# Will this change to a Trainium2 kernel pass its check?

The kernel runs 3 model parts in a row (tinystar, lstm, stablelm) on the 8 cores of one Trainium2 chip. It is written with Tile and Bass and kept as a source tree under src/, which a build step joins into one file. The check builds it, runs it in the instruction-level simulator with the race detector on, and compares the outputs with a reference. The source before the change passes.

## The change

~~~diff
--- a/src/common/stream.py
+++ b/src/common/stream.py
@@ -1,11 +1,28 @@
+import math
 from src.common.order import SYNC
 RING, DEPTH = 3, 3
 class Stream:
     def __init__(self, env):
-        self.env, self.count, self.gate = env, 0, None
+        self.env, self.count, self.gate, self.queue = env, 0, None, []
         self.ring = [[env.tc.alloc_semaphore(f"stream{i}_{j}") for j in range(DEPTH)] for i in range(RING)]
     def hold(self, inst):
         self.gate = inst
+    def later(self, loads):
+        self.queue.append(loads)
+    def pump(self, megabytes, after=None):
+        if after is not None:
+            self.hold(after)
+        while self.queue and megabytes > 0:
+            load = next(self.queue[0], None)
+            if load is None:
+                self.queue.pop(0)
+                continue
+            megabytes -= sum(math.prod(part.shape) for part, _, _ in load[1]) * 2e-6
+            self.issue([load])
+    def need(self, tiles, count):
+        while len(tiles) < count:
+            assert self.queue, "a load is missing from the queue"
+            self.pump(0.1)
     def issue(self, loads):
         for tile, parts in loads:
             pieces = [piece for part in parts for piece in cut(*part)]
--- a/src/lstm/layer.py
+++ b/src/lstm/layer.py
@@ -1,7 +1,7 @@
 from src.common.types import BF16, P
 from src.lstm import config as c
 from src.lstm.load import Weights, first_state
-from src.lstm.output import Slices, WholeBlock
+from src.lstm.output import Slices
 from src.lstm.step import Gates, advance
 class Lstm:
     def __init__(self, env, ins):
@@ -41,8 +41,6 @@
     def finish(self, i, gates):
         state = advance(self.env, gates, self.cell)
         self.env.exchange.gather(self.trail[:, :, i * c.SEQS : (i + 1) * c.SEQS], state[:])
-    def whole(self, j, banks):
-        return WholeBlock(self.env, self.w, j, banks)
     def slice_loads(self):
         self.slices = Slices(self.env, self.w)
         return self.slices.loads(self.ins, self.x)
--- a/src/lstm/load.py
+++ b/src/lstm/load.py
@@ -17,16 +17,11 @@
             out=self.pick[:], in_=self.pick[:], pattern=[[-1, 4], [0, c.PAIR]], compare_op=ALU.is_equal,
             fill=0.0, base=0, channel_multiplier=1,
         )
-        self.rows = arena.tile("l.rows", [1, c.HIDDEN], BF16)
-        nc.gpsimd.dma_start(out=self.rows[:], in_=self.ins["lstm_b_o"].rearrange("(n p) -> n p", n=1))
     def gate_loads(self):
         self.w_back = self.env.arena.tile("l.wback", [P, c.KB, 4, P], BF16)
         self.w_in = self.env.arena.tile("l.win", [P, c.KB, 4, P], BF16)
         for t, name in ((self.w_back, "lstm_w_back"), (self.w_in, "lstm_w_in")):
             yield t, [(t[:, :, i, :], blocks(self.ins[name][:, self.gate_cols(gate)]), 1) for i, gate in enumerate(c.GATES)]
-    def out_loads(self):
-        self.w_o = self.env.arena.tile("l.wo", [P, c.KB, c.HIDDEN], BF16)
-        yield self.w_o, [(self.w_o[:], blocks(self.ins["lstm_w_o"]), 8)]
 def first_state(env, ins):
     nc, arena, eye = env.nc, env.arena, env.consts.ident[0 : c.SEQS, 0 : c.SEQS]
     raw = arena.tile("l.h0raw", [c.SEQS, c.HIDDEN], BF16)
--- a/src/lstm/output.py
+++ b/src/lstm/output.py
@@ -1,36 +1,14 @@
 from src.common.stream import blocks
 from src.common.types import BF16, F32, P
 from src.lstm import config as c
-def add_x(env, out, x, j, k, source=None):
+def add_x(env, out, x, j):
     for n in range(2):
         half, slot = divmod(c.SKIP + 2 * j + n, c.SLOTS)
-        src = source[:, half, slot, :] if source is not None else x[half][:, slot, k % c.X_BLOCKS, :]
         rows = slice(n * c.CHUNK, (n + 1) * c.CHUNK)
-        env.nc.tensor.matmul(out[rows], lhsT=src, rhs=env.consts.ident[:], start=False, stop=True, skip_group_check=True)
-class WholeBlock:
-    def __init__(self, env, w, j, banks):
-        self.env, self.w, self.j = env, w, j
-        self.acc = [env.arena.bank(b, [P, 512], F32, "rows") for b in banks]
-    def residual(self, x):
-        for half, acc in enumerate(self.acc):
-            cols = slice(half * 512, (half + 1) * 512)
-            self.env.nc.tensor.matmul(acc[:], lhsT=self.env.consts.ones[0:1, :], rhs=self.w.rows[0:1, cols], start=True, stop=True)
-            for k in range(4):
-                add_x(self.env, acc[:, k * P : (k + 1) * P], x, self.j, 4 * half + k)
-    def trail(self, half, blocks, trail):
-        cols = slice(half * 512, (half + 1) * 512)
-        for k in blocks:
-            rows = trail[:, k, self.j * P : (self.j + 1) * P]
-            self.env.nc.tensor.matmul(self.acc[half][:], lhsT=rows, rhs=self.w.w_o[:, k, cols], start=False, stop=True, skip_group_check=True)
-    def store(self, half, out):
-        cols = slice(half * 512, (half + 1) * 512)
-        if half:
-            self.env.nc.scalar.copy(out[:, cols], self.acc[half][:])
-        else:
-            self.env.nc.vector.tensor_copy(out[:, cols], self.acc[half][:])
+        env.nc.tensor.matmul(out[rows], lhsT=x[:, half, slot, :], rhs=env.consts.ident[:], start=False, stop=True, skip_group_check=True)
 class Slices:
     def __init__(self, env, w):
-        self.env, self.w = env, w
+        self.env, self.w, self.there = env, w, []
     def loads(self, ins, x):
         env, at = self.env, self.env.ds(self.env.pid * P, P)
         self.w_o = env.arena.tile("l.wos", [P, c.KB, P], BF16)
@@ -39,12 +17,14 @@
         yield self.row, [(self.row[:], ins["lstm_b_o"][at].rearrange("(n p) -> n p", n=1), 1)]
         self.x = env.arena.tile("l.slice", [P, 2, c.SLOTS, c.CHUNK], BF16)
         mine = [half[:, :, env.ds(env.pid % c.X_BLOCKS, 1), :].rearrange("p r one t -> p r (one t)") for half in x]
+        self.there.append(self.x)
         yield self.x, [(self.x[:, i], src, 1) for i, src in enumerate(mine)]
     def block(self, j, trail, bank):
         env, nc = self.env, self.env.nc
+        env.stream.need(self.there, 1)
         acc = env.arena.bank(bank, [P, P], F32, "slice")
         nc.tensor.matmul(acc[:], lhsT=env.consts.ones[0:1, :], rhs=self.row[:], start=True, stop=True)
-        add_x(env, acc[:], None, j, 0, source=self.x)
+        add_x(env, acc[:], self.x, j)
         for k in range(c.KB):
             rows = trail[:, k, j * P : (j + 1) * P]
             nc.tensor.matmul(acc[:], lhsT=rows, rhs=self.w_o[:, k, :], start=False, stop=True, skip_group_check=True)
--- a/src/lstm/plan.py
+++ b/src/lstm/plan.py
@@ -5,8 +5,6 @@
     return [
         Region("l.win", c.KB * 512 * 2, "t1.att", "values"),
         Region("l.wback", c.KB * 512 * 2, "t1.att", "values"),
-        Region("l.wo", c.KB * c.HIDDEN * 2, "t1.att", "early"),
-        Region("l.rows", c.HIDDEN * 2, "begin", "early"),
         Region("l.gates", 128 * 2, "begin", "values"),
         Region("l.pick", 4 * c.PAIR * 2, "begin", "values"),
         Region("l.h0raw", c.HIDDEN * 2, "begin", "begin"),
@@ -17,9 +15,10 @@
         Region("l.x0", x, "t1.up", "early"),
         Region("l.x1", x, "t1.up", "values"),
         Region("l.trail", c.KB * c.ROWS * 2, "t1.up", "end"),
-        Region("l.slice", 2 * c.SLOTS * c.CHUNK * 2, "early", "end"),
+        Region("l.slice", 2 * c.SLOTS * c.CHUNK * 2, "hand", "end"),
+        Region("l.mine", 128 * 2, "hand", "early"),
         Region("l.part", 5 * 128 * 2, "values", "end"),
-        Region("l.wos", c.KB * 128 * 2, "early", "end"),
+        Region("l.wos", c.KB * 128 * 2, "hand", "end"),
         Region("l.bos", 128 * 2, "begin", "end"),
     ]
 
--- a/src/lstm/step.py
+++ b/src/lstm/step.py
@@ -26,7 +26,7 @@
         cols = slice((i % 2) * c.SEQS, (i % 2 + 1) * c.SEQS)
         for g in range(4):
             for k in range(c.KB):
-                self.add(self.acc[g // 2][:, g % 2, cols], self.w.w_back[:, k, g, :], state(k))
+                self.last = self.add(self.acc[g // 2][:, g % 2, cols], self.w.w_back[:, k, g, :], state(k))
         return [acc[:, :, cols] for acc in self.acc]
 def advance(env, gates, cell):
     nc = env.nc
--- a/src/schedule.py
+++ b/src/schedule.py
@@ -1,4 +1,5 @@
 from contextlib import ExitStack
+from itertools import islice
 from src.common import consts
 from src.common.arena import Arena
 from src.common.env import Env
@@ -15,6 +16,7 @@
 from src.tinystar import plan as tinystar_plan
 from src.tinystar.layer import TinyStar
 STAGES = ["begin", "t0.att", "t0.up", "t0.down", "t1.att", "t1.up", "t1.down", "hand", "early", "qkv", "scores", "values", "end"]
+WINDOW = 1.1
 STATE = 5.9
 def regions():
     return consts.regions() + tinystar_plan.regions() + lstm_plan.regions() + stablelm_plan.regions()
@@ -43,14 +45,15 @@
     stable.begin()
     stream.issue(w[1].up_loads())
     tiny.mlp_up(0)
-    stream.issue(w[1].down_loads())
+    down = w[1].down_loads()
+    stream.issue(islice(down, 3))
     tiny.mlp_down(0)
     stream.hold(tiny.project(1))
+    stream.issue(down)
     stream.issue(lstm.w.gate_loads())
-    stream.issue(lstm.w.out_loads())
     stream.issue(stable.keys.loads("t1.att"))
     tiny.attend(1)
-    env.exchange.open(lstm.shared() + stable.shared() + homes, 15)
+    env.exchange.open(lstm.shared() + stable.shared() + homes, 16)
     stream.issue(stable.keys.loads("t1.up"))
     tiny.mlp_up(1)
     stream.issue(stable.keys.loads("t1.down"))
@@ -59,32 +62,27 @@
     nc, rows = env.nc, tiny.result()
     weave = Weave(env, 7)
     part = env.arena.tile("l.part", [P, 5, P], BF16)
-    def store_x(x):
-        nc.scalar.dma_start(out=outs[1][0:P, :], in_=x[:, 0:1024])
     def recurrence():
         lstm.open_pair(0)
         gates = lstm.recur(0)
         nc.scalar.preload_act_table_set("exp_and_others")
         yield 3.0
         yield Wait(6.5)
-        env.stream.hold(lstm.drive(steps=1, first=0))
-        for loads in (stable.keys.loads("hand"), stable.w.qkv_loads(), lstm.slice_loads()):
-            env.stream.issue(loads)
+        here = lstm.drive(steps=1, first=0)
+        env.stream.pump(WINDOW, after=here)
         lstm.finish(0, gates)
         yield 2.5
         lstm.drive(steps=1, first=1)
         yield 2.5
         yield Wait(3.4)
         for i in range(1, lstm_config.STEPS):
-            lstm.finish(i, lstm.recur(i))
+            gates = lstm.recur(i)
+            env.stream.pump(WINDOW if i + 1 < lstm_config.STEPS else 1e9, after=lstm.gates.last)
+            lstm.finish(i, gates)
             yield 1.8
             wait = STATE
             if i == 1:
-                nc.scalar.dma_start(out=y0[:, 0, :], in_=rows[:])
-                env.exchange.to_first(y0, rows[:])
-                block = lstm.whole(0, (4, 5))
-                block.residual(lstm.x)
-                weave.add(1, stablelm(block), STATE)
+                weave.add(1, stablelm(), STATE)
             if i == 6:
                 weave.add(2, others(), STATE + 1.5)
             if i % 2 and i + 1 < lstm_config.STEPS:
@@ -94,23 +92,34 @@
                 wait -= 3.2
             yield Wait(wait)
         yield from row_slices(env, lstm, part, y1, range(5, 6))
-    def stablelm(block):
-        yield from stable.start(block, store_x, lstm.trail)
+    def stablelm():
+        mine = env.arena.tile("l.mine", [P, P], BF16)
+        nc.vector.tensor_copy(mine[:], lstm.slice_block(0, 4)[:])
+        env.exchange.gather(stable.x[:].rearrange("b (r n) -> b r n", r=8), mine[:])
+        yield 1.0
+        yield Wait(5.5)
+        nc.scalar.dma_start(out=outs[1][0:P, :], in_=stable.x[:])
+        yield from stable.start()
         for _ in keys:
             pass
         yield from stable.attention()
         yield from stable.finish(outs[2])
     def others():
+        nc.scalar.dma_start(out=y0[:, 0, :], in_=rows[:])
+        env.exchange.to_first(y0, rows[:])
         yield from row_slices(env, lstm, part, y1, range(1, 5))
         store_tokens(env, y0, outs[0])
         store_rows(env, y1, outs[1], 1, 5)
     with by_hand(env.tc):
         lstm.take(rows)
         stable.open()
+        for loads in (stable.keys.loads("hand"), stable.w.qkv_loads(), lstm.slice_loads(), stable.value_loads("hand")):
+            env.stream.later(loads)
         keys = stable.keys.turn()
         weave.add(0, recurrence())
         weave.add(3, keys)
         weave.run()
+        env.stream.pump(1e9)
         store_rows(env, y1, outs[1], 5, 6)
 def row_slices(env, lstm, part, home, blocks):
     for j in blocks:
--- a/src/stablelm/config.py
+++ b/src/stablelm/config.py
@@ -9,6 +9,6 @@
 RES = 4
 PIECES = 16
 PER = SEQS // PIECES
-KEYS_BY = (("t1.att", 3), ("t1.up", 7), ("t1.down", 12), ("hand", 16))
-VALUES_BY = (("qkv", 3), ("scores", 14), ("values", 16))
+KEYS_BY = (("t1.att", 6), ("t1.up", 9), ("t1.down", 12), ("hand", 16))
+VALUES_BY = (("hand", 4), ("scores", 14), ("values", 16))
 
--- a/src/stablelm/layer.py
+++ b/src/stablelm/layer.py
@@ -10,35 +10,28 @@
         self.keys, self.values = Keys(env, ins["stablelm_k_past"]), []
     def shared(self):
         self.all = self.env.arena.tile("s.all", [P, 8, 2, c.SEQS], BF16)
-        return [self.all[:], self.ys]
+        self.x = self.env.arena.tile("s.x", [P, c.HALF], BF16)
+        return [self.all[:], self.ys, self.x[:]]
     def begin(self):
         self.w.biases()
     def open(self):
         self.qz = self.env.arena.tile("s.qz", [P, c.HEADS, 2, c.SEQS], BF16)
         self.env.nc.gpsimd.memset(self.qz[:], 0.0)
-    def start(self, block, store_x, trail):
-        env, nc, w = self.env, self.env.nc, self.w
-        x = env.arena.tile("s.x", [P, c.WIDTH], BF16)
-        for half in range(2):
-            for k in range(0, 8, 4):
-                block.trail(half, range(k, k + 4), trail)
-                yield 1.1
-            block.store(half, x)
-        store_x(x)
-        env.stream.issue(self.value_loads("qkv"))
-        nc.gpsimd.tensor_copy(x[:, c.HALF :], x[:, 0 : c.HALF])
+    def start(self):
+        env, nc, w, x = self.env, self.env.nc, self.w, self.x
         self.res = env.arena.tile("s.res", [P, c.SHARD], BF16)
-        nc.scalar.dma_start(out=self.res[:], in_=x[:, env.ds(env.pid * c.SHARD, c.SHARD)])
+        nc.scalar.dma_start(out=self.res[:], in_=x[:, env.ds(env.pid % 4 * c.SHARD, c.SHARD)])
         hat = qkv.norm_rows(env, x)
         yield Wait(5.0)
         h = qkv.norm_turned(env, w, hat)
         yield 0.5
         yield Wait(2.4)
+        env.stream.need(w.qkv, 4)
         qk, self.val = yield from qkv.project(env, w, h)
         qkv.rotate(env, w, qk)
         dup = qkv.double_queries(env, qk)
         self.snew = qkv.new_scores(env, qk)
-        env.stream.issue(self.value_loads("scores"))
+        env.stream.later(self.value_loads("scores"))
         yield Wait(2.4)
         qkv.turn_queries(env, dup, self.qz)
         yield 0.4
@@ -48,8 +41,8 @@
         sc = yield from attend.scores(env, self.qz, self.keys.pieces)
         pz = env.arena.tile("s.pz", [P, 2, c.HEADS, 2, c.SEQS], BF16)
         nc.gpsimd.memset(pz[:], 0.0)
-        env.stream.issue(self.value_loads("values"))
-        env.stream.issue(w.out_loads())
+        env.stream.later(self.value_loads("values"))
+        env.stream.later(w.out_loads())
         yield Wait(0.8)
         s = attend.turn_scores(env, sc)
         yield 1.1
@@ -59,15 +52,17 @@
         half = attend.new_values(env, pnew, self.val)
         yield 1.6
         yield Wait(1.4)
+        env.stream.need(self.values, c.PIECES)
         accs = yield from attend.products(env, self.values, pz)
         mix = attend.combine(env, accs, half)
         env.exchange.gather(self.all[:].rearrange("p r k b -> p r (k b)"), mix[:].rearrange("p k b -> p (k b)"))
         yield Wait(7.5)
     def finish(self, out):
         env, nc = self.env, self.env.nc
+        env.stream.need(self.w.o, 1)
         acc = env.arena.bank(5, [P, c.SHARD], F32, "y")
         for k in range(c.KB):
-            nc.tensor.matmul(acc[:], lhsT=self.all[:, k // 2, k % 2, :], rhs=self.w.o[:, k, :], start=k == 0, stop=k == c.KB - 1)
+            nc.tensor.matmul(acc[:], lhsT=self.all[:, k // 2, k % 2, :], rhs=self.w.o[0][:, k, :], start=k == 0, stop=k == c.KB - 1)
         y = env.arena.tile("s.y", [P, c.SHARD], BF16)
         nc.vector.tensor_add(y[:], acc[:], self.res[:])
         yield 2.5
--- a/src/stablelm/load.py
+++ b/src/stablelm/load.py
@@ -3,7 +3,7 @@
 from src.stablelm import config as c
 class Weights:
     def __init__(self, env, ins):
-        self.env, self.ins = env, ins
+        self.env, self.ins, self.qkv, self.o = env, ins, [], []
     def biases(self):
         nc, arena, ins = self.env.nc, self.env.arena, self.ins
         self.rows = arena.tile("s.rows", [1, 3, c.SHARD], BF16)
@@ -24,11 +24,15 @@
         self.turn = arena.tile("s.turn", [P, 2, c.TURN], F32)
         nc.vector.tensor_copy(self.turn[:], spread[:])
     def qkv_loads(self):
-        self.qkv = self.env.arena.tile("s.wqkv", [P, c.KB, 3, c.SHARD], BF16)
-        yield self.qkv, [(self.qkv[:, :, i, :], blocks(self.ins[f"stablelm_w_{n}"]), 4) for i, n in enumerate("qkv")]
+        for q in range(4):
+            t = self.env.arena.tile(f"s.wqkv{q}", [P, c.KB // 4, 3, c.SHARD], BF16)
+            rows = slice(q * c.WIDTH // 4, (q + 1) * c.WIDTH // 4)
+            self.qkv.append(t)
+            yield t, [(t[:, :, i, :], blocks(self.ins[f"stablelm_w_{n}"][rows]), 1) for i, n in enumerate("qkv")]
     def out_loads(self):
-        self.o = self.env.arena.tile("s.wo", [P, c.KB, c.SHARD], BF16)
-        yield self.o, [(self.o[:], blocks(self.ins["stablelm_w_o"]), 4)]
+        t = self.env.arena.tile("s.wo", [P, c.KB, c.SHARD], BF16)
+        self.o.append(t)
+        yield t, [(t[:], blocks(self.ins["stablelm_w_o"]), 4)]
 def cache_piece(env, past, name, i):
     tile = env.arena.tile(name, [P, c.PER, 256], BF16)
     rows = past[i * c.PER : (i + 1) * c.PER].rearrange("b h s e -> b (h s e)").rearrange("b (p f) -> p b f", p=P)
@@ -46,6 +50,7 @@
     def turn(self):
         env, nc, turns = self.env, self.env.nc, 0
         for i in range(c.PIECES):
+            env.stream.need(self.pieces, i + 1)
             for n in range(0, c.PER, 4):
                 turned = env.arena.bank(self.BANKS[turns % 2], [P, 4, 256], BF16, "kt")
                 part = self.pieces[i][:, n : n + 4, :]
--- a/src/stablelm/plan.py
+++ b/src/stablelm/plan.py
@@ -3,13 +3,12 @@
 def regions():
     piece = c.PER * 256 * 2
     out = [
-        Region("s.wqkv", c.KB * 3 * c.SHARD * 2, "hand", "qkv"),
         Region("s.wo", c.KB * c.SHARD * 2, "values", "end"),
         Region("s.rows", 3 * c.SHARD * 2, "begin", "qkv"),
         Region("s.stack", 128 * 2, "begin", "begin"),
         Region("s.cols", 32 * 4, "begin", "qkv"),
         Region("s.turn", 2 * c.TURN * 4, "begin", "qkv"),
-        Region("s.x", c.WIDTH * 2, "early", "end"),
+        Region("s.x", c.HALF * 2, "t1.up", "end"),
         Region("s.hat", c.HALF * 2, "qkv", "qkv"),
         Region("s.h", c.KB * c.SEQS * 2, "qkv", "qkv"),
         Region("s.qk", 2 * c.SHARD * 4, "qkv", "qkv"),
@@ -31,6 +30,7 @@
         Region("s.y", c.SHARD * 2, "values", "end"),
         Region("s.res", c.SHARD * 2, "qkv", "end"),
     ]
+    out += [Region(f"s.wqkv{q}", c.KB // 4 * 3 * c.SHARD * 2, "hand", "qkv") for q in range(4)]
     since = lambda table, i: next(stage for stage, n in table if i < n)
     out += [Region(f"s.k{i}", piece, since(c.KEYS_BY, i), "scores") for i in range(c.PIECES)]
     out += [Region(f"s.v{i}", piece, since(c.VALUES_BY, i), "values") for i in range(c.PIECES)]
--- a/src/stablelm/qkv.py
+++ b/src/stablelm/qkv.py
@@ -25,7 +25,7 @@
         acc = arena.bank(bank, [P, n, c.SHARD], F32, "qkv")
         nc.tensor.matmul(acc[:], lhsT=env.consts.ones[0:1, :], rhs=w.rows[:, part, :], start=True, stop=False)
         for k in range(c.KB):
-            nc.tensor.matmul(acc[:], lhsT=h[:, k, :], rhs=w.qkv[:, k, part, :], start=False, stop=k == c.KB - 1)
+            nc.tensor.matmul(acc[:], lhsT=h[:, k, :], rhs=w.qkv[k // 4][:, k % 4, part, :], start=False, stop=k == c.KB - 1)
             if k % 4 == 3:
                 yield 0.55 * n
         flat = acc[:].rearrange("b i n -> b (i n)")
~~~

## Review

The diff moves loads into a queue, moves s.x into the shared set and changes the stages of many regions. The first question is what src/schedule.py does before the change: the order of loads, the exchange opening with count 15, and where row_slices, Weave and lstm.slice_block stand.

~~~text
$ cat -n src/schedule.py | sed -n '1,80p'
1	from contextlib import ExitStack
2	from src.common import consts
3	from src.common.arena import Arena
4	from src.common.env import Env
5	from src.common.exchange import Exchange
6	from src.common.order import by_hand
7	from src.common.stream import Stream
8	from src.common.types import BF16, P
9	from src.common.weave import Wait, Weave
10	from src.lstm import config as lstm_config
11	from src.lstm import plan as lstm_plan
12	from src.lstm.layer import Lstm
13	from src.stablelm import plan as stablelm_plan
14	from src.stablelm.layer import StableLm
15	from src.tinystar import plan as tinystar_plan
16	from src.tinystar.layer import TinyStar
17	STAGES = ["begin", "t0.att", "t0.up", "t0.down", "t1.att", "t1.up", "t1.down", "hand", "early", "qkv", "scores", "values", "end"]
18	STATE = 5.9
19	def regions():
20	    return consts.regions() + tinystar_plan.regions() + lstm_plan.regions() + stablelm_plan.regions()
21	def run(tc, ins, outs):
22	    with ExitStack() as stack:
23	        env = Env(tc, stack, Arena(tc, stack, regions(), STAGES))
24	        env.consts = consts.Consts(env.arena)
25	        env.stream = Stream(env)
26	        tiny, lstm, stable = TinyStar(env, ins), Lstm(env, ins), StableLm(env, ins)
27	        y0 = tc.nc.dram_tensor("y0_rows", [P, 8, 768], BF16)[:, :, :]
28	        y1 = tc.nc.dram_tensor("y1_parts", [P, 8, 5 * P], BF16)[:, :, :]
29	        env.exchange = Exchange(env)
30	        env.exchange.open(tiny.shared(), 2)
31	        tokens(env, tiny, lstm, stable, ins, [y0, y1])
32	        steps(env, tiny, lstm, stable, y0, y1, outs)
33	        env.exchange.close()
34	def tokens(env, tiny, lstm, stable, ins, homes):
35	    w, stream = tiny.w, env.stream
36	    tiny.begin(ins)
37	    stream.issue(w[0].query_loads())
38	    stream.hold(tiny.project(0))
39	    for loads in (w[0].out_loads, w[0].up_loads, w[0].down_loads, w[1].query_loads, w[1].out_loads):
40	        stream.issue(loads())
41	    tiny.attend(0)
42	    lstm.begin()
43	    stable.begin()
44	    stream.issue(w[1].up_loads())
45	    tiny.mlp_up(0)
46	    stream.issue(w[1].down_loads())
47	    tiny.mlp_down(0)
48	    stream.hold(tiny.project(1))
49	    stream.issue(lstm.w.gate_loads())
50	    stream.issue(lstm.w.out_loads())
51	    stream.issue(stable.keys.loads("t1.att"))
52	    tiny.attend(1)
53	    env.exchange.open(lstm.shared() + stable.shared() + homes, 15)
54	    stream.issue(stable.keys.loads("t1.up"))
55	    tiny.mlp_up(1)
56	    stream.issue(stable.keys.loads("t1.down"))
57	    tiny.mlp_down(1)
58	def steps(env, tiny, lstm, stable, y0, y1, outs):
59	    nc, rows = env.nc, tiny.result()
60	    weave = Weave(env, 7)
61	    part = env.arena.tile("l.part", [P, 5, P], BF16)
62	    def store_x(x):
63	        nc.scalar.dma_start(out=outs[1][0:P, :], in_=x[:, 0:1024])
64	    def recurrence():
65	        lstm.open_pair(0)
66	        gates = lstm.recur(0)
67	        nc.scalar.preload_act_table_set("exp_and_others")
68	        yield 3.0
69	        yield Wait(6.5)
70	        env.stream.hold(lstm.drive(steps=1, first=0))
71	        for loads in (stable.keys.loads("hand"), stable.w.qkv_loads(), lstm.slice_loads()):
72	            env.stream.issue(loads)
73	        lstm.finish(0, gates)
74	        yield 2.5
75	        lstm.drive(steps=1, first=1)
76	        yield 2.5
77	        yield Wait(3.4)
78	        for i in range(1, lstm_config.STEPS):
79	            lstm.finish(i, lstm.recur(i))
80	            yield 1.8
~~~

The diff changes several Region lines, so memory sharing is at stake. This look asks for the list of Region lines in src/, with the first and last stage of each.

~~~text
$ grep -rnE 'Region\(|Region:|class |alloc_semaphore|wait_ge|then_inc|\.hold\(|\.gate' src
src/tinystar/layer.py:20:class TinyStar:
src/tinystar/plan.py:5:        Region("t.x", c.WIDTH * 4, "begin", "t1.down"),
src/tinystar/plan.py:6:        Region("t.xin", c.WIDTH * 2, "begin", "t0.att"),
src/tinystar/plan.py:7:        Region("t.hat", c.WIDTH * 2, "begin", "t1.up"),
src/tinystar/plan.py:8:        Region("t.h", c.WIDTH * 2, "begin", "t1.up"),
src/tinystar/plan.py:9:        Region("t.q", c.HEADS * 128 * 2, "begin", "t1.att"),
src/tinystar/plan.py:10:        Region("t.own", 2 * 128 * 2, "begin", "t1.att"),
src/tinystar/plan.py:11:        Region("t.v", 10 * 128 * 2, "begin", "t1.att"),
src/tinystar/plan.py:12:        Region("t.mix", c.WIDTH * 2, "begin", "t1.att"),
src/tinystar/plan.py:13:        Region("t.hid", c.HIDDEN * 2, "t0.up", "t1.down"),
src/tinystar/plan.py:14:        Region("t.which", 16 * 64 * 4, "begin", "begin"),
src/tinystar/plan.py:15:        Region("t.inv0", 2048, "begin", "t1.att"),
src/tinystar/plan.py:16:        Region("t.inv1", 2048, "begin", "t1.att"),
src/tinystar/plan.py:17:        Region("t.tri", 2 * 64 * 2, "begin", "t1.att"),
src/tinystar/plan.py:18:        Region("t.kv", 8 * 128 * 2, "begin", "t1.att"),
src/tinystar/plan.py:19:        Region("t.raw0", 8 * 256 * 2, "begin", "t0.att"),
src/tinystar/plan.py:20:        Region("t.raw1", 8 * 256 * 2, "begin", "t1.att"),
src/tinystar/plan.py:21:        Region("t.rows", c.LAYERS * c.WIDTH * 2, "begin", "t1.down"),
src/tinystar/plan.py:22:        Region("t.cols0", 128 * 4, "begin", "t1.down"),
src/tinystar/plan.py:23:        Region("t.cols1", 128 * 4, "begin", "t1.down"),
src/tinystar/plan.py:24:        Region("t.stack0", 128 * 2, "begin", "begin"),
src/tinystar/plan.py:25:        Region("t.stack1", 128 * 2, "begin", "begin"),
src/tinystar/plan.py:26:        Region("t.out", c.WIDTH * 2, "hand", "early"),
src/tinystar/plan.py:28:    out += [Region(f"t.p{i}", 1024, "begin", "t1.att") for i in range(6)]
src/tinystar/plan.py:34:            Region(f"t.wq{l}", c.KB * c.WIDTH * 2, *att[l]),
src/tinystar/plan.py:35:            Region(f"t.wkv{l}", c.KB * 2 * c.HEAD * 2, *att[l]),
src/tinystar/plan.py:36:            Region(f"t.wo{l}", c.KB * c.WIDTH * 2, *att[l]),
src/tinystar/plan.py:38:        out += [Region(f"t.wup{l}.{i}", c.HIDDEN * 2, *up[l]) for i in range(c.PIECES)]
src/tinystar/plan.py:39:        out += [Region(f"t.wdown{l}.{i}", c.DOWN_BLOCKS * c.WIDTH * 2, *down[l]) for i in range(c.PIECES)]
src/tinystar/attend.py:18:class Attention:
src/tinystar/load.py:13:class Biases:
src/tinystar/load.py:43:class Weights:
src/schedule.py:38:    stream.hold(tiny.project(0))
src/schedule.py:48:    stream.hold(tiny.project(1))
src/schedule.py:49:    stream.issue(lstm.w.gate_loads())
src/schedule.py:70:        env.stream.hold(lstm.drive(steps=1, first=0))
src/common/arena.py:8:class Region:
src/common/arena.py:40:class Arena:
src/common/stream.py:3:class Stream:
src/common/stream.py:5:        self.env, self.count, self.gate = env, 0, None
(122 lines in all)
~~~

src/schedule.py showed the exchange opening at line 53 with count 15. src/tinystar/plan.py line 26 gives t.out the stages hand to early, while the diff moves reads of rows into others(), added at i equal to 6. How does src/common/arena.py place regions, and what orders a tile after the older holder of the same bytes?

~~~text
$ cat -n src/common/arena.py | sed -n '1,80p'
1	import random
2	from dataclasses import dataclass
3	from src.common.types import BANK_BYTES
4	SBUF_BYTES = 186 * 1024
5	ALIGN = 64
6	TRIES = 20000
7	@dataclass(frozen=True)
8	class Region:
9	    name: str
10	    bytes: int
11	    first: str
12	    last: str
13	def first_fit(order):
14	    placed, where = [], {}
15	    for name, size, first, last in order:
16	        offset = 0
17	        for lo, hi in sorted((o, o + s) for o, s, b, e in placed if b <= last and first <= e):
18	            if offset + size <= lo:
19	                break
20	            offset = max(offset, hi)
21	        placed.append((offset, size, first, last))
22	        where[name] = offset
23	    return where, max(o + s for o, s, _, _ in placed)
24	def layout(regions, stages, limit):
25	    at = {s: n for n, s in enumerate(stages)}
26	    order = [(r.name, -(-r.bytes // ALIGN) * ALIGN, at[r.first], at[r.last]) for r in regions]
27	    assert len({r[0] for r in order}) == len(order), "arena: a region is listed twice"
28	    order.sort(key=lambda r: (-r[3], r[2], -r[1]))
29	    where, high = first_fit(order)
30	    rand = random.Random(0)
31	    for _ in range(TRIES):
32	        if high <= limit:
33	            return where
34	        other = order[:]
35	        other.insert(rand.randrange(len(other)), other.pop(rand.randrange(len(other))))
36	        there, top = first_fit(other)
37	        if top <= high:
38	            order, where, high = other, there, top
39	    raise ValueError(f"arena: the plan needs {high} bytes, {limit} are there")
40	class Arena:
41	    def __init__(self, tc, stack, regions, stages):
42	        self.tc, self.nc = tc, tc.nc
43	        self.regions = {r.name: r for r in regions}
44	        self.where = layout(regions, stages, SBUF_BYTES)
45	        self.sbuf = stack.enter_context(tc.sbuf_pool(name="arena", bufs=1))
46	        self.psum = stack.enter_context(tc.psum_pool(name="banks", bufs=1))
47	    def tile(self, name, shape, dtype):
48	        size = dtype_bytes(dtype)
49	        for n in shape[1:]:
50	            size *= n
51	        assert size <= self.regions[name].bytes, f"{name}: {size} bytes asked, {self.regions[name].bytes} planned"
52	        return self.sbuf.tile(list(shape), dtype, name=name.replace(".", "_"), tag=name, offset=self.where[name])
53	    def bank(self, first, shape, dtype, name="acc"):
54	        return self.psum.tile(list(shape), dtype, name=f"{name}_b{first}", tag=f"bank{first}", offset=first * BANK_BYTES)
55	def dtype_bytes(dtype):
56	    return {"bfloat16": 2, "float32": 4, "int32": 4, "uint32": 4}[str(dtype).split(".")[-1]]
~~~

The question of load order in src/schedule.py was answered up to line 80. This look asks how stream.py lines 9 onward issue a load: which queue, which semaphore of the ring, and how the gate instruction is waited on.

~~~text
$ cat -n src/common/stream.py | sed -n '1,60p'
1	from src.common.order import SYNC
2	RING, DEPTH = 3, 3
3	class Stream:
4	    def __init__(self, env):
5	        self.env, self.count, self.gate = env, 0, None
6	        self.ring = [[env.tc.alloc_semaphore(f"stream{i}_{j}") for j in range(DEPTH)] for i in range(RING)]
7	    def hold(self, inst):
8	        self.gate = inst
9	    def issue(self, loads):
10	        for tile, parts in loads:
11	            pieces = [piece for part in parts for piece in cut(*part)]
12	            sems = self.ring[self.count % RING][: len(pieces)]
13	            self.count += 1
14	            done = {(sem, 16 * len(pieces[i::DEPTH])): [tile] for i, sem in enumerate(sems)}
15	            with self.env.tc.tile_critical(done=done):
16	                if self.gate is not None:
17	                    self.env.tc.add_manual_dep(self.env.tc.active_crit_inst, self.gate.ins.name, SYNC, reason="stream hold")
18	                    self.gate = None
19	                for n, (out, source) in enumerate(pieces):
20	                    if n >= DEPTH:
21	                        self.env.nc.sync.wait_ge(sems[n % DEPTH], 16 * (n // DEPTH))
22	                    self.env.nc.sync.dma_start(out=out, in_=source).then_inc(sems[n % DEPTH], 16)
23	def cut(part, source, cuts):
24	    size = part.shape[1] // cuts
25	    return [(part[:, i * size : (i + 1) * size], source[:, i * size : (i + 1) * size]) for i in range(cuts)]
26	def blocks(source):
27	    return source.rearrange("(k p) n -> p k n", p=128)
~~~

The exchange is opened with 16 in place of 15 because the diff gathers into stable.x as well. This look asks what the count means in src/common/exchange.py, and how gather, to_first and close use semaphores.

~~~text
$ cat -n src/common/exchange.py | sed -n '1,80p'
1	from contextlib import ExitStack
2	from concourse import mybir
3	from concourse.replica_groups import get_cc_xor_peer_info
4	from src.common.types import CORES
5	ARMS = 128
6	class Exchange:
7	    def __init__(self, env):
8	        self.env, self.tc, self.phase = env, env.tc, ExitStack()
9	    def open(self, outs, sems):
10	        self.close()
11	        self.cc = self.phase.enter_context(self.tc.collective(replica_groups=[list(range(CORES))], shared_outs=outs, sems=sems))
12	        self.free = list(self.cc.sems)
13	    def close(self):
14	        self.phase.close()
15	    def gather(self, out, src, pattern="R p f -> S p R f"):
16	        sem = self.free.pop(0)
17	        inc = self.cc.remote_dma_broadcast_einops(out, src, remote_sem=sem, repeat=pattern)
18	        self.cc.wait_inc(sem, inc, acquire=[out])
19	    def store(self, out, src):
20	        self.env.nc.sync.dma_start(out=out, in_=src, cond=self.env.pid == 0)
21	    def to_first(self, out, src):
22	        sem = self.free.pop(0)
23	        for arm in self.tc.SwitchCoreId([mybir.EngineType.Pool], n=ARMS):
24	            rank = arm.logical % CORES
25	            if rank:
26	                peer = get_cc_xor_peer_info(arm.logical, rank)
27	                self.cc.remote_dma(
28	                    out[:, rank], src, remote_sem=sem, pid=peer.peer_pid, routing_id=peer.peer_routing_id,
29	                    dma_engine_mask=peer.peer_dma_mask,
30	                )
31	            else:
32	                masks = [get_cc_xor_peer_info(arm.logical + r, r).peer_dma_mask for r in range(1, CORES)]
33	                self.cc.wait_inc(sem, sum(m.bit_count() for m in masks), acquire=[out])
~~~

src/common/arena.py line 17 lets regions share bytes once their stages are disjoint, and lines 47 to 52 name a fixed offset. src/common/exchange.py lines 13 to 23 take one semaphore for each gather or to_first. The open hazard is t.out, planned to early. What are all s. regions and their stages in src/stablelm/plan.py?

~~~text
$ cat -n src/stablelm/plan.py | sed -n '1,40p'
1	from src.common.arena import Region
2	from src.stablelm import config as c
3	def regions():
4	    piece = c.PER * 256 * 2
5	    out = [
6	        Region("s.wqkv", c.KB * 3 * c.SHARD * 2, "hand", "qkv"),
7	        Region("s.wo", c.KB * c.SHARD * 2, "values", "end"),
8	        Region("s.rows", 3 * c.SHARD * 2, "begin", "qkv"),
9	        Region("s.stack", 128 * 2, "begin", "begin"),
10	        Region("s.cols", 32 * 4, "begin", "qkv"),
11	        Region("s.turn", 2 * c.TURN * 4, "begin", "qkv"),
12	        Region("s.x", c.WIDTH * 2, "early", "end"),
13	        Region("s.hat", c.HALF * 2, "qkv", "qkv"),
14	        Region("s.h", c.KB * c.SEQS * 2, "qkv", "qkv"),
15	        Region("s.qk", 2 * c.SHARD * 4, "qkv", "qkv"),
16	        Region("s.prod", c.SHARD * 4, "qkv", "qkv"),
17	        Region("s.by0", 2 * 128 * 4, "qkv", "qkv"),
18	        Region("s.by1", 2 * 128 * 4, "qkv", "qkv"),
19	        Region("s.val", c.SHARD * 4, "qkv", "values"),
20	        Region("s.qdup", 2 * c.SHARD * 2, "qkv", "qkv"),
21	        Region("s.qz", c.SEQS * 8 * 2, "hand", "scores"),
22	        Region("s.pz", c.SEQS * 16 * 2, "scores", "values"),
23	        Region("s.sc", c.RES * c.SEQS * 4, "scores", "scores"),
24	        Region("s.e", c.RES * c.SEQS * 4, "scores", "values"),
25	        Region("s.p", c.RES * c.SEQS * 2, "scores", "values"),
26	        Region("s.new", c.SHARD * 4, "values", "values"),
27	        Region("s.half", c.HEADS * c.SEQS * 4, "values", "values"),
28	        Region("s.odd", c.HEADS * c.SEQS * 4, "values", "values"),
29	        Region("s.mix", 2 * c.SEQS * 2, "values", "values"),
30	        Region("s.all", 16 * c.SEQS * 2, "t1.up", "end"),
31	        Region("s.y", c.SHARD * 2, "values", "end"),
32	        Region("s.res", c.SHARD * 2, "qkv", "end"),
33	    ]
34	    since = lambda table, i: next(stage for stage, n in table if i < n)
35	    out += [Region(f"s.k{i}", piece, since(c.KEYS_BY, i), "scores") for i in range(c.PIECES)]
36	    out += [Region(f"s.v{i}", piece, since(c.VALUES_BY, i), "values") for i in range(c.PIECES)]
37	    return out
~~~

The lines of the arena show that tiles go through sbuf_pool with an offset and a tag. What does the library in lib/concourse do when a tile is taken at an offset that overlaps an older tile, and when an older tile is read after that?

~~~text
$ grep -rnE 'offset=.*tile|released|overlap|stale|use.after|free_tile|is_released' docs
(library or docs, not printed)
~~~

src/tinystar/plan.py line 26 places t.out from hand to early, and src/schedule.py line 59 takes rows from tiny.result(). Does tiny.result in src/tinystar/layer.py hand out the t.out tile, and which engine writes it?

~~~text
$ cat -n src/tinystar/layer.py | sed -n '30,90p'
30	    def shared(self):
31	        return [raw[:] for raw in self.raw]
32	    def begin(self, ins):
33	        env = self.env
34	        self.x = load_tokens(env, ins["tinystar_x"])
35	        env.biases = Biases(env, ins)
36	        self.seen = load_steps(env)
37	    def project(self, l):
38	        env, w, x, q, own, raw = self.env, self.w[l], self.x, self.q, self.own, self.raw[l]
39	        with by_hand(env.tc):
40	            keep_warm(env, 2, 12)
41	            h = norm(env, x, w, "g_a", "b_a", between=None if l else lambda: (env.biases.turn(0), keep_warm(env, 2, 6)))
42	            keys_values(env, w, h, own)
43	            env.exchange.gather(raw[:].rearrange("e r two t -> e r (two t)"), own[0 : c.HEAD].rearrange("e two t -> e (two t)"))
44	            queries(env, w, h, q)
45	            if l:
46	                env.nc.gpsimd.memset(q[c.PEAK_ROW : c.PEAK_ROW + 1], 0.0)
47	            else:
48	                self.first_rows()
49	                env.biases.turn(1)
50	            env.nc.scalar.preload_act_table_set("natural_log_exp_and_others")
51	            self.mixed = env.arena.tile("t.mix", [P, c.KB, P], BF16)
52	            self.att = Attention(env, q, self.kv, own, self.masks, self.v, self.mixed)
53	            for g in range(c.GROUPS):
54	                self.att.peak_own(g)
55	            keep_warm(env, 6, 10)
56	            for half in range(2):
57	                there = env.nc.vector.tensor_copy(self.kv[0 : c.HEAD, 0, half], raw[:, :, 0, half * c.CHUNK : (half + 1) * c.CHUNK])
58	            turn_values(env, raw, own, self.v)
59	        return there
60	    def first_rows(self):
61	        env = self.env
62	        self.masks = triangles(env)
63	        query_rows(env, self.q, self.seen)
64	        key_rows(env, self.kv, self.own)
65	        env.nc.gpsimd.memset(self.v[:, :, c.HEAD :], 1.0)
66	    def attend(self, l):
67	        env, w = self.env, self.w[l]
68	        with by_hand(env.tc):
69	            self.att.run()
70	            add_product(env, self.x, lambda b: self.mixed[:, b, :], lambda b, cols: w.o[:, b, cols], c.KB, env.biases.row("b_o", l))
71	    def mlp_up(self, l):
72	        env, w = self.env, self.w[l]
73	        with by_hand(env.tc):
74	            keep_warm(env, 5, 16)
75	            h = norm(env, self.x, w, "g_m", "b_m")
76	            env.nc.scalar.preload_act_table_set("gelu_apprx_tanh_and_others")
77	            self.hid = env.arena.tile("t.hid", [P, c.HB, P], BF16)
78	            up(env, w, h, self.hid)
79	    def mlp_down(self, l):
80	        with by_hand(self.env.tc):
81	            down(self.env, self.w[l], self.hid, self.x)
82	    def result(self):
83	        out = self.env.arena.tile("t.out", [P, c.WIDTH], BF16)
84	        self.env.nc.vector.tensor_copy(out[:, 0:384], self.x[:, 0:384])
85	        self.env.nc.scalar.copy(out[:, 384:], self.x[:, 384:])
86	        return out
~~~

src/schedule.py lines 1 to 80 were read; the steps function goes on. This look asks how weave orders parts.

~~~text
$ cat -n src/common/weave.py | sed -n '1,60p'
1	from dataclasses import dataclass
2	from src.common.order import keep_warm
3	WARM_US, WARM_MOST = 0.3, 12
4	@dataclass(frozen=True)
5	class Wait:
6	    us: float
7	@dataclass
8	class Lane:
9	    chain: object
10	    rank: int
11	    ready: float
12	class Weave:
13	    def __init__(self, env, warm_bank):
14	        self.env, self.warm_bank, self.now, self.lanes = env, warm_bank, 0.0, []
15	    def add(self, rank, chain, after=0.0):
16	        self.lanes.append(Lane(chain, rank, self.now + after))
17	        self.lanes.sort(key=lambda lane: lane.rank)
18	    def run(self):
19	        while self.lanes:
20	            lane = next((lane for lane in self.lanes if lane.ready <= self.now + 1e-6), None)
21	            if lane is None:
22	                self.idle(min(lane.ready for lane in self.lanes))
23	                continue
24	            cost = next(lane.chain, None)
25	            if cost is None:
26	                self.lanes.remove(lane)
27	            elif isinstance(cost, Wait):
28	                lane.ready = self.now + cost.us
29	            else:
30	                self.now += cost
31	                lane.ready = self.now
32	    def idle(self, until):
33	        count = int((until - self.now) / WARM_US) - 1
34	        if count > 0:
35	            keep_warm(self.env, self.warm_bank, min(count, WARM_MOST))
36	        self.now = until
~~~

src/tinystar/layer.py lines 82 to 86 write t.out from the vector and scalar engines and return it. src/stablelm/plan.py shows s.hat, s.h and others starting at qkv, after t.out is planned to end. What sizes, constants and remaining regions decide whether first_fit gives bytes of t.out to a tile taken before others runs?

~~~text
$ grep -rnE '^(SEQS|CHUNK|WIDTH|HIDDEN|HEADS|KB|SHARD|HALF|TURN|PAIR|SLOTS|SKIP|ROWS|STEPS|X_BLOCKS|PER|RES|HEAD|LAYERS|[A-Z_]+, [A-Z_, ]+) = |Region\(f?"[^ts]|^    x = ' src
src/tinystar/config.py:2:LAYERS = 2
src/tinystar/config.py:3:TOKENS, WIDTH, HEADS, HEAD, HIDDEN = 1024, 768, 12, 64, 3072
src/tinystar/config.py:6:CHUNK = 64
src/tinystar/config.py:8:KB = WIDTH // P
src/tinystar/config.py:14:MASK_ROW, PEAK_ROW = 64, 96
src/tinystar/attend.py:3:LO, HI = slice(0, c.CHUNK), slice(c.CHUNK, P)
src/tinystar/attend.py:5:PEAK_BANKS, SCORE_BANKS, SUM_BANKS, ROW_BANK = (0, 1), (2, 3, 4), (5, 6), 7
src/tinystar/load.py:10:    x = arena.tile("t.x", [P, c.WIDTH], F32)
src/common/stream.py:2:RING, DEPTH = 3, 3
src/common/weave.py:3:WARM_US, WARM_MOST = 0.3, 12
src/common/consts.py:6:        Region("const.ident", P * 2, "begin", "end"),
src/common/consts.py:7:        Region("const.ident32", P * 4, "begin", "end"),
src/common/consts.py:8:        Region("const.ones", P * 2, "begin", "end"),
src/common/consts.py:9:        Region("const.power", 4, "begin", "end"),
src/common/consts.py:10:        Region("const.wide", BANK_F32 * 2, "begin", "end"),
src/lstm/config.py:2:STEPS, SEQS, HIDDEN = 8, 96, 1024
src/lstm/config.py:3:ROWS = STEPS * SEQS
src/lstm/config.py:4:PAIR = 2 * SEQS
src/lstm/config.py:5:KB = HIDDEN // P
src/lstm/config.py:6:X_BLOCKS = 6
src/lstm/config.py:7:CHUNK, SLOTS = 64, 8
src/lstm/config.py:8:SKIP = 4
src/lstm/plan.py:4:    x = c.SLOTS * c.X_BLOCKS * c.CHUNK * 2
src/lstm/plan.py:6:        Region("l.win", c.KB * 512 * 2, "t1.att", "values"),
src/lstm/plan.py:7:        Region("l.wback", c.KB * 512 * 2, "t1.att", "values"),
src/lstm/plan.py:8:        Region("l.wo", c.KB * c.HIDDEN * 2, "t1.att", "early"),
src/lstm/plan.py:9:        Region("l.rows", c.HIDDEN * 2, "begin", "early"),
src/lstm/plan.py:10:        Region("l.gates", 128 * 2, "begin", "values"),
src/lstm/plan.py:11:        Region("l.pick", 4 * c.PAIR * 2, "begin", "values"),
src/lstm/plan.py:12:        Region("l.h0raw", c.HIDDEN * 2, "begin", "begin"),
src/lstm/plan.py:13:        Region("l.h0", c.KB * c.SEQS * 2, "begin", "early"),
src/lstm/plan.py:14:        Region("l.c0raw", 128 * 2, "begin", "begin"),
src/lstm/plan.py:15:        Region("l.cell", c.SEQS * 4, "begin", "end"),
src/lstm/plan.py:16:        Region("l.xown", 2 * c.X_BLOCKS * c.CHUNK * 2, "hand", "hand"),
src/lstm/plan.py:17:        Region("l.x0", x, "t1.up", "early"),
src/lstm/plan.py:18:        Region("l.x1", x, "t1.up", "values"),
src/lstm/plan.py:19:        Region("l.trail", c.KB * c.ROWS * 2, "t1.up", "end"),
src/lstm/plan.py:20:        Region("l.slice", 2 * c.SLOTS * c.CHUNK * 2, "early", "end"),
src/lstm/plan.py:21:        Region("l.part", 5 * 128 * 2, "values", "end"),
src/lstm/plan.py:22:        Region("l.wos", c.KB * 128 * 2, "early", "end"),
(48 lines in all)
~~~

A grep in docs pointed to docs/trainium-docs/programming-models/02-tile.md lines 29 to 50, on tiles placed by offset. What does that page say of the first write of an overlapping tile, and of a read of the older tile that comes after it in program order?

~~~text
$ cat -n docs/trainium-docs/programming-models/02-tile.md | sed -n '26,60p'
(library or docs, not printed)
~~~

02-tile.md lines 46 to 58 say that overlapping offset tiles are allowed, and that a first write waits for the last use of older tiles on its bytes. The placement terms put t.out likely on bytes of s.qk and s.prod. Which last use counts when the older tile is read later in program order: does lib/concourse report a deadlock there?

~~~text
$ grep -rnE '[Dd]eadlock|last use|[Ss]lot.*(release|overlap)|overlap.*(slot|tile)' lib/concourse
(library or docs, not printed)
~~~

The grep showed that the scheduler raises a DeadlockException when something stays parked, and tile_scheduler_rust.pyi line 25 names slot waits and byte waits; it did not show how a later use of an older tile is counted. The open question for the check: is the late read of t.out refused as a cycle?

## Verdict

1. The change moves two reads of rows, a scalar DMA into y0 and to_first, from step i == 1 into others(), added at i == 6. rows is t.out (src/tinystar/layer.py:82-86), still planned hand to early (src/tinystar/plan.py:26).
2. Before, both reads stood ahead of stablelm in program order. Now stablelm, added at i == 1, likely takes its qkv tiles first.
3. arena.py:17 lets t.out share bytes with regions that start at qkv or later. first_fit, worked by hand with config values partly inferred and without any random reordering, likely puts t.out on bytes of s.qk and s.prod (qkv) and of s.v11 (scores). The exact offset is open.
4. 02-tile.md:46-58: the first write of an overlapping tile waits for the last use of the older one. That last use is now later in the hand-given order, behind the writer and the recurrence, so the wait likely closes a cycle. The scheduler raises a DeadlockException for something parked for good. The rival outcome, a read of another tensor's bytes, is open because the counting of later uses was not read.
5. Exchange count: each gather or to_first takes one semaphore (exchange.py:15-22); one gather is added and 15 becomes 16, but the full list was not counted. Open, low weight.
6. Queue order and need() in the stream: Slices.block, turn and finish call need() before they use the loaded tiles. Whether each load is ordered soon enough is open, low weight. The t.out lifetime weighs most.

Forecast: deadlock.

## The check

~~~text
tile_stack_tinystar_lstm_stablelm.py: 31 modules, 1467 lines
E   concourse.bass_interp.DeadlockException: Deadlock detected!
E   Tile s_v15_4164 (needed by I-4968, InstRemoteWaitInc from src/common/stream.py:32) is waiting for a slot of tag 's.v15' of pool 'arena' (bufs=1); live tiles on the bytes of that tag's free slots: s_k2_1413.
E   Tile s_wo_4452 (needed by I-4973, InstRemoteWaitInc from src/common/stream.py:32) is waiting for a slot of tag 's.wo' of pool 'arena' (bufs=1); live tiles on the bytes of that tag's free slots: s_k0_1403, s_k1_1408.
E   Tile s_v14_4159 (needed by I-4963, InstRemoteWaitInc from src/common/stream.py:32) is waiting for a slot of tag 's.v14' of pool 'arena' (bufs=1); live tiles on the bytes of that tag's free slots: s_k5_1428, s_k6_1701.
E   Tile s_v7_3374 (needed by I-4928, InstRemoteWaitInc from src/common/stream.py:32) is waiting for a slot of tag 's.v7' of pool 'arena' (bufs=1); live tiles on the bytes of that tag's free slots: s_wqkv2_2656.
E   Tile s_v11_3394 (needed by I-4948, InstRemoteWaitInc from src/common/stream.py:32) is waiting for a slot of tag 's.v11' of pool 'arena' (bufs=1); live tiles on the bytes of that tag's free slots: s_wqkv3_2687.
E   Tile s_v4_3359 (needed by I-4913, InstRemoteWaitInc from src/common/stream.py:32) is waiting for a slot of tag 's.v4' of pool 'arena' (bufs=1); live tiles on the bytes of that tag's free slots: s_wqkv0_2467, s_wqkv1_2647.
E   Tile s_v5_3364 (needed by I-4918, InstRemoteWaitInc from src/common/stream.py:32) is waiting for a slot of tag 's.v5' of pool 'arena' (bufs=1); live tiles on the bytes of that tag's free slots: s_wqkv1_2647.
E   Tile s_pz_3784 (needed by I-3785, InstMemset from src/stablelm/layer.py:43) is waiting for a slot of tag 's.pz' of pool 'arena' (bufs=1); live tiles on the bytes of that tag's free slots: s_wqkv0_2467.
E   Tile s_v8_3379 (needed by I-4933, InstRemoteWaitInc from src/common/stream.py:32) is waiting for a slot of tag 's.v8' of pool 'arena' (bufs=1); live tiles on the bytes of that tag's free slots: s_wqkv2_2656.
E   Tile s_h_3013 (needed by I-3032, InstActivation from src/common/norm.py:26) is waiting for a slot of tag 's.h' of pool 'arena' (bufs=1); live tiles on the bytes of that tag's free slots: t_out_2030.
E   Tile qkv_b4_3049 (needed by I-3050, InstMatmult from src/stablelm/qkv.py:26) is waiting for a slot of tag 'bank4' of pool 'banks' (bufs=1); all of that tag's slots are held by turned_b4_3014.
E   If the tiles on a line above must be live at the same time, raise bufs= for their tag or give some of them another tag.
E   If tiles on the same bytes must be live at the same time, give one of them other bytes, for example with offset= or a larger ring window.
Core 0 deadlocked waiting for tile slot s_v15_4164 (space=SB, bytes=524288, tag=Some("s.v15_arena_95")) in I-4968
Core 0 deadlocked waiting for tile slot s_wo_4452 (space=SB, bytes=1048576, tag=Some("s.wo_arena_95")) in I-4973
Core 0 deadlocked waiting for tile slot s_v14_4159 (space=SB, bytes=524288, tag=Some("s.v14_arena_95")) in I-4963
Core 0 deadlocked waiting for tile slot s_v7_3374 (space=SB, bytes=524288, tag=Some("s.v7_arena_95")) in I-4928
Core 0 deadlocked waiting for tile slot s_v11_3394 (space=SB, bytes=524288, tag=Some("s.v11_arena_95")) in I-4948
Core 0 deadlocked waiting for tile slot s_v4_3359 (space=SB, bytes=524288, tag=Some("s.v4_arena_95")) in I-4913
Core 0 deadlocked waiting for tile slot s_v5_3364 (space=SB, bytes=524288, tag=Some("s.v5_arena_95")) in I-4918
Core 0 deadlocked waiting for tile slot s_pz_3784 (space=SB, bytes=524288, tag=Some("s.pz_arena_95")) in I-3785
Core 0 deadlocked waiting for tile slot s_v8_3379 (space=SB, bytes=524288, tag=Some("s.v8_arena_95")) in I-4933
Core 0 deadlocked waiting for tile slot s_h_3013 (space=SB, bytes=524288, tag=Some("s.h_arena_95")) in I-3032
Core 0 deadlocked waiting for tile slot s_h_3013 (space=SB, bytes=524288, tag=Some("s.h_arena_95")) in I-3019
Core 0 deadlocked waiting for tile slot qkv_b4_3049 (space=PSUM, bytes=262144, tag=Some("bank4_banks_98")) in I-3050
(cores stuck: [0]; every core's waits and its program are in check.log)
1 failed
~~~

## Finding the cause

The check answered the open question: the build refuses the kernel with a slot deadlock, and s.h waits for the bytes of t.out; the bank line names turned_b4 too. Which tinystar regions, with their stages, share the plan with t.out if it is kept longer?

~~~text
$ cat -n src/tinystar/plan.py | sed -n '1,42p'
1	from src.common.arena import Region
2	from src.tinystar import config as c
3	def regions():
4	    out = [
5	        Region("t.x", c.WIDTH * 4, "begin", "t1.down"),
6	        Region("t.xin", c.WIDTH * 2, "begin", "t0.att"),
7	        Region("t.hat", c.WIDTH * 2, "begin", "t1.up"),
8	        Region("t.h", c.WIDTH * 2, "begin", "t1.up"),
9	        Region("t.q", c.HEADS * 128 * 2, "begin", "t1.att"),
10	        Region("t.own", 2 * 128 * 2, "begin", "t1.att"),
11	        Region("t.v", 10 * 128 * 2, "begin", "t1.att"),
12	        Region("t.mix", c.WIDTH * 2, "begin", "t1.att"),
13	        Region("t.hid", c.HIDDEN * 2, "t0.up", "t1.down"),
14	        Region("t.which", 16 * 64 * 4, "begin", "begin"),
15	        Region("t.inv0", 2048, "begin", "t1.att"),
16	        Region("t.inv1", 2048, "begin", "t1.att"),
17	        Region("t.tri", 2 * 64 * 2, "begin", "t1.att"),
18	        Region("t.kv", 8 * 128 * 2, "begin", "t1.att"),
19	        Region("t.raw0", 8 * 256 * 2, "begin", "t0.att"),
20	        Region("t.raw1", 8 * 256 * 2, "begin", "t1.att"),
21	        Region("t.rows", c.LAYERS * c.WIDTH * 2, "begin", "t1.down"),
22	        Region("t.cols0", 128 * 4, "begin", "t1.down"),
23	        Region("t.cols1", 128 * 4, "begin", "t1.down"),
24	        Region("t.stack0", 128 * 2, "begin", "begin"),
25	        Region("t.stack1", 128 * 2, "begin", "begin"),
26	        Region("t.out", c.WIDTH * 2, "hand", "early"),
27	    ]
28	    out += [Region(f"t.p{i}", 1024, "begin", "t1.att") for i in range(6)]
29	    att = [("begin", "t0.att"), ("begin", "t1.att")]
30	    up = [("begin", "t0.up"), ("t0.up", "t1.up")]
31	    down = [("begin", "t0.down"), ("t0.down", "t1.down")]
32	    for l in range(c.LAYERS):
33	        out += [
34	            Region(f"t.wq{l}", c.KB * c.WIDTH * 2, *att[l]),
35	            Region(f"t.wkv{l}", c.KB * 2 * c.HEAD * 2, *att[l]),
36	            Region(f"t.wo{l}", c.KB * c.WIDTH * 2, *att[l]),
37	        ]
38	        out += [Region(f"t.wup{l}.{i}", c.HIDDEN * 2, *up[l]) for i in range(c.PIECES)]
39	        out += [Region(f"t.wdown{l}.{i}", c.DOWN_BLOCKS * c.WIDTH * 2, *down[l]) for i in range(c.PIECES)]
40	    return out
~~~

The deadlock output says that s.h is needed at src/common/norm.py line 26 while t.out is live. Which lines of the changed src/schedule.py read rows, and which stablelm and value loads can come before them in program order?

~~~text
$ cat -n src/schedule.py | sed -n '58,137p'
58	    tiny.mlp_up(1)
59	    stream.issue(stable.keys.loads("t1.down"))
60	    tiny.mlp_down(1)
61	def steps(env, tiny, lstm, stable, y0, y1, outs):
62	    nc, rows = env.nc, tiny.result()
63	    weave = Weave(env, 7)
64	    part = env.arena.tile("l.part", [P, 5, P], BF16)
65	    def recurrence():
66	        lstm.open_pair(0)
67	        gates = lstm.recur(0)
68	        nc.scalar.preload_act_table_set("exp_and_others")
69	        yield 3.0
70	        yield Wait(6.5)
71	        here = lstm.drive(steps=1, first=0)
72	        env.stream.pump(WINDOW, after=here)
73	        lstm.finish(0, gates)
74	        yield 2.5
75	        lstm.drive(steps=1, first=1)
76	        yield 2.5
77	        yield Wait(3.4)
78	        for i in range(1, lstm_config.STEPS):
79	            gates = lstm.recur(i)
80	            env.stream.pump(WINDOW if i + 1 < lstm_config.STEPS else 1e9, after=lstm.gates.last)
81	            lstm.finish(i, gates)
82	            yield 1.8
83	            wait = STATE
84	            if i == 1:
85	                weave.add(1, stablelm(), STATE)
86	            if i == 6:
87	                weave.add(2, others(), STATE + 1.5)
88	            if i % 2 and i + 1 < lstm_config.STEPS:
89	                lstm.open_pair((i + 1) // 2)
90	                lstm.drive()
91	                yield 3.2
92	                wait -= 3.2
93	            yield Wait(wait)
94	        yield from row_slices(env, lstm, part, y1, range(5, 6))
95	    def stablelm():
96	        mine = env.arena.tile("l.mine", [P, P], BF16)
97	        nc.vector.tensor_copy(mine[:], lstm.slice_block(0, 4)[:])
98	        env.exchange.gather(stable.x[:].rearrange("b (r n) -> b r n", r=8), mine[:])
99	        yield 1.0
100	        yield Wait(5.5)
101	        nc.scalar.dma_start(out=outs[1][0:P, :], in_=stable.x[:])
102	        yield from stable.start()
103	        for _ in keys:
104	            pass
105	        yield from stable.attention()
106	        yield from stable.finish(outs[2])
107	    def others():
108	        nc.scalar.dma_start(out=y0[:, 0, :], in_=rows[:])
109	        env.exchange.to_first(y0, rows[:])
110	        yield from row_slices(env, lstm, part, y1, range(1, 5))
111	        store_tokens(env, y0, outs[0])
112	        store_rows(env, y1, outs[1], 1, 5)
113	    with by_hand(env.tc):
114	        lstm.take(rows)
115	        stable.open()
116	        for loads in (stable.keys.loads("hand"), stable.w.qkv_loads(), lstm.slice_loads(), stable.value_loads("hand")):
117	            env.stream.later(loads)
118	        keys = stable.keys.turn()
119	        weave.add(0, recurrence())
120	        weave.add(3, keys)
121	        weave.run()
122	        env.stream.pump(1e9)
123	        store_rows(env, y1, outs[1], 5, 6)
124	def row_slices(env, lstm, part, home, blocks):
125	    for j in blocks:
126	        env.nc.scalar.copy(part[:, j - 1, :], lstm.slice_block(j, 4 + j % 2)[:])
127	        yield 1.2
128	    cols = slice((blocks[0] - 1) * P, blocks[-1] * P)
129	    mine = part[:].rearrange("p j n -> p (j n)")[:, cols]
130	    env.nc.scalar.dma_start(out=home[:, 0, cols], in_=mine)
131	    env.exchange.to_first(home[:, :, cols], mine)
132	def store_rows(env, y1, out, first, last):
133	    rows = out[first * P : last * P, :].rearrange("(j p) (r n) -> p r j n", p=P, r=8)
134	    env.exchange.store(rows, y1[:, :, (first - 1) * P : (last - 1) * P].rearrange("p r (j n) -> p r j n", n=P))
135	def store_tokens(env, y0, out):
136	    for half in range(2):
137	        rows = out[512 * half : 512 * half + 512, :].rearrange("(r t) f -> t r f", t=64)
~~~

The output says that qkv_b4 waits for turned_b4, a second wait besides s.h. This look asks which lines in src take the banks named turned and qkv, and which lines use s.h and s.hat.

~~~text
$ grep -rnE '"turned"|"qkv"\)|"s\.h"|"s\.hat"|rows\[:\]|turned\(' src
src/schedule.py:108:        nc.scalar.dma_start(out=y0[:, 0, :], in_=rows[:])
src/schedule.py:109:        env.exchange.to_first(y0, rows[:])
src/common/norm.py:32:        turned = env.arena.bank(banks[i], [P, half, P], BF16, "turned")
src/lstm/layer.py:22:            turned = env.arena.bank(6 + i, [P, c.X_BLOCKS, c.CHUNK], BF16, "turned")
src/stablelm/layer.py:26:        h = qkv.norm_turned(env, w, hat)
src/stablelm/plan.py:7:        Region("s.rows", 3 * c.SHARD * 2, "begin", "qkv"),
src/stablelm/plan.py:9:        Region("s.cols", 32 * 4, "begin", "qkv"),
src/stablelm/plan.py:10:        Region("s.turn", 2 * c.TURN * 4, "begin", "qkv"),
src/stablelm/plan.py:12:        Region("s.hat", c.HALF * 2, "qkv", "qkv"),
src/stablelm/plan.py:13:        Region("s.h", c.KB * c.SEQS * 2, "qkv", "qkv"),
src/stablelm/plan.py:14:        Region("s.qk", 2 * c.SHARD * 4, "qkv", "qkv"),
src/stablelm/plan.py:15:        Region("s.prod", c.SHARD * 4, "qkv", "qkv"),
src/stablelm/plan.py:16:        Region("s.by0", 2 * 128 * 4, "qkv", "qkv"),
src/stablelm/plan.py:17:        Region("s.by1", 2 * 128 * 4, "qkv", "qkv"),
src/stablelm/plan.py:19:        Region("s.qdup", 2 * c.SHARD * 2, "qkv", "qkv"),
src/stablelm/plan.py:33:    out += [Region(f"s.wqkv{q}", c.KB // 4 * 3 * c.SHARD * 2, "hand", "qkv") for q in range(4)]
src/stablelm/load.py:10:        for i, n in enumerate("qkv"):
src/stablelm/load.py:31:            yield t, [(t[:, :, i, :], blocks(self.ins[f"stablelm_w_{n}"][rows]), 1) for i, n in enumerate("qkv")]
src/stablelm/qkv.py:7:    hat = env.arena.tile("s.hat", [P, c.HALF], BF16)
src/stablelm/qkv.py:10:def norm_turned(env, w, hat):
src/stablelm/qkv.py:11:    h = env.arena.tile("s.h", [P, c.KB, P], BF16)
src/stablelm/qkv.py:13:        turned = env.arena.bank(BANKS[i], [P, 4, P], BF16, "turned")
src/stablelm/qkv.py:25:        acc = arena.bank(bank, [P, n, c.SHARD], F32, "qkv")
~~~

The regions in src/tinystar/plan.py use names such as c.PIECES and c.DOWN_BLOCKS. This look asks for the values of those names in src/tinystar/config.py, so that the load of each stage can be summed.

~~~text
$ cat -n src/tinystar/config.py | sed -n '1,20p'
1	from src.common.types import P
2	LAYERS = 2
3	TOKENS, WIDTH, HEADS, HEAD, HIDDEN = 1024, 768, 12, 64, 3072
4	EPS = 1e-05
5	SCALE = 0.125
6	CHUNK = 64
7	CHUNKS = TOKENS // CHUNK
8	KB = WIDTH // P
9	HB = HIDDEN // P
10	PIECES = 6
11	DOWN_BLOCKS = HB // PIECES
12	GROUP = 4
13	GROUPS = HEADS // GROUP
14	MASK_ROW, PEAK_ROW = 64, 96
15	COL = dict(g_a=(0, KB, P), b_a=(12, KB, P), b_k=(24, 1, HEAD), b_v=(26, 1, HEAD), g_m=(0, KB, P), b_m=(12, KB, P), b_up=(24, HB, P))
16	STACKS = ("g_a", "b_a", "b_k", "b_v"), ("g_m", "b_m", "b_up")
17	ROW = dict(b_q=0, b_o=32, b_down=64)
~~~

src/schedule.py lines 107 to 109 show the two moved reads of rows in others, added at i == 6, and the plan still ends t.out at early. Of lines 12 to 15 of src/stablelm/qkv.py the grep printed line 13 alone; the wait for turned_b4 is likely a consequence. Does keeping t.out to values clear the waits and still fit?

The message says that s_h_3013 waits for its bytes while t_out_2030 is live. The change moved two reads of rows to lines 108 and 109 of src/schedule.py, inside others(), which joins the weave at i == 6. stablelm() joins at i == 1 and takes s.h earlier. src/tinystar/plan.py line 26 still ends t.out at early, so the arena gave its bytes to s.h, which starts at qkv. In the hand-set order the write of s.h waits for the last use of t.out, and that use stands behind it. The wait of qkv_b4 for turned_b4 and those for the s.wqkv and s.k tiles are likely consequences, since the projection and scores come after s.h.

~~~diff
--- a/src/tinystar/plan.py
+++ b/src/tinystar/plan.py
@@ -23,7 +23,7 @@
         Region("t.cols1", 128 * 4, "begin", "t1.down"),
         Region("t.stack0", 128 * 2, "begin", "begin"),
         Region("t.stack1", 128 * 2, "begin", "begin"),
-        Region("t.out", c.WIDTH * 2, "hand", "early"),
+        Region("t.out", c.WIDTH * 2, "hand", "values"),
     ]
     out += [Region(f"t.p{i}", 1024, "begin", "t1.att") for i in range(6)]
     att = [("begin", "t0.att"), ("begin", "t1.att")]
~~~

The wait of s.h for t.out goes away, and the check likely passes. The main risk is the arena: the longer t.out changes the placement order, and layout with its random search may fail to find a plan within 186 KiB. Another wait hidden behind this one is possible.

~~~text
tile_stack_tinystar_lstm_stablelm.py: 31 modules, 1467 lines
Relative error of output 0 in the simulator: 4.519e-03
Relative error of output 1 in the simulator: 4.793e-03
Relative error of output 2 in the simulator: 5.906e-03
1 passed
~~~

## Why

The change moved two reads of t.out, the scalar DMA into y0 and to_first, into others() in src/schedule.py, which joins the weave at i == 6; stablelm(), which writes s.h, joins at i == 1. src/tinystar/plan.py still ended t.out at early, so s.h, planned from qkv, could share its bytes. By 02-tile.md, where tiles placed with offset= overlap, the first write of one is held until the last use of each tile that was written before it on those bytes; here that use stood behind the write. The build stopped with s_h_3013 waiting on live t_out_2030. Extending t.out to values was the one edit, and the check passed; the runs do not isolate the other listed waits. In these runs, t.out ending at early held with both reads ahead of stablelm() and failed with them in others(), where ending at values held.

Read before the verdict: src/schedule.py:1-80, src/common/arena.py:1-80, src/common/stream.py:1-60, src/common/exchange.py:1-80, src/stablelm/plan.py:1-40, src/tinystar/layer.py:30-90, src/common/weave.py:1-60, docs/trainium-docs/programming-models/02-tile.md:26-60.
